# Will this change to a Trainium2 kernel pass its check?

The kernel runs 3 model parts in a row (stable3, qwenmoe, mobilellm) on the 8 cores of one Trainium2 chip. It is written with Tile and Bass and kept as a source tree under src/, which a build step joins into one file. The check builds it, runs it in the instruction-level simulator with the race detector on, and compares the outputs with a reference. The source before the change passes.

## The change

~~~diff
--- a/src/common/consts.py
+++ b/src/common/consts.py
@@ -6,7 +6,8 @@
 BUFFERS = [
     Buf("c.eye", (P,), BF, "setup", "end"),
     Buf("c.ones", (P,), BF, "setup", "end"),
-    Buf("c.rows", (16,), BF, "setup", "end"),
+    Buf("c.rows12", (12,), BF, "setup", "end", 96),
+    Buf("c.rows16", (16,), BF, "setup", "end"),
     Buf("c.dull", (512,), BF, "setup", "end"),
     Buf("c.who", (4,), F32, "setup", "end"),
     Buf("c.eps", (1,), F32, "setup", "end"),
@@ -22,9 +23,10 @@
     make_identity(nc, cx.eye[:])
     cx.ones = cx.arena.sb("c.ones")
     nc.vector.memset(cx.ones[:], 1.0)
-    cx.rows_of = cx.arena.sb("c.rows")
+    cx.rows_of = {n: cx.arena.sb(f"c.rows{n}") for n in (12, 16)}
     with nc.allow_low_precision(reason="one 1 and seven 0 per sum"):
-        nc.vector.tensor_reduce(cx.rows_of[:], cx.eye[:].rearrange("k (R p) -> k p R", p=16), AX.X, ALU.add)
+        for n, rows in cx.rows_of.items():
+            nc.vector.tensor_reduce(rows[:], cx.eye[: 8 * n, : 8 * n].rearrange("k (R p) -> k p R", p=n), AX.X, ALU.add)
     cx.dull = cx.arena.sb("c.dull")
     nc.vector.memset(cx.dull[:], 1.0)
     cx.eps = cx.arena.sb("c.eps")
--- a/src/common/exchange.py
+++ b/src/common/exchange.py
@@ -1,5 +1,4 @@
-from src.common.base import BF, CORES, GROUPS, Buf
-ROWS = 16
+from src.common.base import BF, CORES, GROUPS, P, Buf
 WORDS = {
     "scatter": dict(rearrange="R p S f -> S p R f"),
     "gather": dict(repeat="R p f -> S p R f"),
@@ -7,10 +6,10 @@
     "gather rows": dict(repeat="R p f -> S (R p) f"),
 }
 class Route:
-    def __init__(self, name, kind, shape, alone=False):
-        self.name, self.kind, self.shape, self.alone = name, kind, shape, alone
+    def __init__(self, name, kind, shape, alone=False, parts=P):
+        self.name, self.kind, self.shape, self.alone, self.parts = name, kind, shape, alone, parts
     def buffer(self):
-        return Buf(self.name, self.shape, BF, "setup", "end")
+        return Buf(self.name, self.shape, BF, "setup", "end", self.parts)
 class Exchange:
     def __init__(self, cx, stack, routes):
         self.cx, self.routes = cx, {r.name: (i, r) for i, r in enumerate(routes)}
@@ -29,5 +28,5 @@
     for r in range(CORES):
         cx.nc.tensor.matmul(bank, cx.eye[:], slots[:, r], start=r == 0, stop=last and r == CORES - 1, skip_group_check=not last)
 def fold_rows(cx, bank, slots, first=True):
-    cx.nc.tensor.matmul(bank, cx.rows_of[:], slots, start=first, stop=True, skip_group_check=not first)
+    cx.nc.tensor.matmul(bank, cx.rows_of[bank.shape[0]][:], slots, start=first, stop=True, skip_group_check=not first)
 
--- a/src/mobilellm/attend.py
+++ b/src/mobilellm/attend.py
@@ -1,6 +1,5 @@
 from src.common.base import ALU
 from src.common.softmax import softmax
-from src.common.views import strided
 from src.mobilellm.config import COUPLES, E, GROUPS, ROWS, S, SLOTS
 def scores(cx):
     bank = cx.arena.ps("m.scores")
@@ -30,16 +29,20 @@
 def values(cx):
     nc, a = cx.nc, cx.arena
     bank, vals = a.ps("m.mix"), cx.stream["m.vals"]
-    nc.tensor.matmul(bank[:], cx.m_vrows[:], cx.m_diag[:], start=True, stop=False, skip_group_check=True)
-    for i in range(SLOTS):
+    for i in range(0, SLOTS, 2):
         for q in range(GROUPS):
-            last = q == GROUPS - 1 and i == SLOTS - 1
-            w, rows = vals[:, q, E * i : E * (i + 1)], slice(12 * q, 12 * q + 12)
-            nc.tensor.matmul(bank[:, rows], w, cx.m_pT[:, i, q], start=False, stop=last, skip_group_check=True)
+            w, rows = vals[:, q, E * i : E * (i + 2)], slice(12 * q, 12 * q + 12)
+            first, last = i == 0 and q == 0, i == SLOTS - 2 and q == GROUPS - 1
+            nc.tensor.matmul(bank[:, :, rows], w, cx.m_pT[:, i : i + 2, q], start=first, stop=last, skip_group_check=True)
+            if first:
+                nc.tensor.matmul(bank[:64, 0], cx.m_vrows[:], cx.m_diag[:], start=False, stop=False, skip_group_check=True)
     cx.stream.retire("m.vals")
-    cx.m_mix, odd, moved = a.sb("m.mix"), a.sb("m.odd"), a.ps("m.odd")
-    nc.vector.tensor_copy(odd[:], strided(bank[:], 1, [[2, 4], [9, 12]]))
-    nc.vector.tensor_copy(cx.m_mix[:64], strided(bank[:], 0, [[2, 5], [9, 12]]))
-    nc.tensor.matmul(moved[64:], cx.eye[:64, :64], odd[:], start=True, stop=True)
-    nc.scalar.copy(cx.m_mix[64:, :4], moved[64:])
+    halves, whole, cx.m_mix = a.sb("m.halves"), a.ps("m.whole"), a.sb("m.mix")
+    for half in range(2):
+        p = slice(64 * half, 64 * half + 64)
+        nc.vector.tensor_copy(halves[p], bank[p, half].rearrange("p (b h) -> p h b", h=9))
+    nc.tensor.matmul(whole[:64], cx.m_eye2[:], halves[:, 0:9:2], start=True, stop=True)
+    nc.tensor.matmul(whole[64:, :4], cx.m_eye2[:], halves[:, 1:9:2], start=True, stop=True)
+    nc.vector.tensor_copy(cx.m_mix[:, :4], whole[:, :4])
+    nc.vector.tensor_copy(cx.m_mix[:64, 4], whole[:64, 4])
 
--- a/src/mobilellm/plan.py
+++ b/src/mobilellm/plan.py
@@ -7,10 +7,11 @@
     Buf("m.g", (2, J), BF, "prepare", "m.mlp"),
     Buf("m.cs", (2, 32), BF, "s.norm", "prepare"),
     Buf("m.rope", (2, 2, 128), BF, "prepare", "m.rotate"),
-    Buf("m.roll", (3, 64), BF, "prepare", "prepare"),
+    Buf("m.roll", (2, 64), BF, "prepare", "prepare"),
+    Buf("m.eye2", (64,), BF, "prepare", "m.values"),
     Buf("m.pick", (KV, ROWS), BF, "prepare", "m.newvals", 12),
     Buf("m.qblk", (COUPLES, ROWS), BF, "prepare", "m.scores"),
-    Buf("m.kT", (COUPLES, S + 2), BF, "m.keys", "m.scores"),
+    Buf("m.kT", (COUPLES, S + 2), BF, "m.qkv", "m.scores"),
     Buf("m.own", (J, 12), F32, "m.qkv", "m.oproj"),
     Buf("m.xg", (J, 12), BF, "m.qkv", "m.qkv"),
     Buf("m.sq", (J, 12), BF, "m.qkv", "m.qkv"),
@@ -24,7 +25,7 @@
     Buf("m.diag", (ROWS,), BF, "m.weights", "m.values", ROWS),
     Buf("m.mask", (ROWS,), BF, "prepare", "m.weights"),
     Buf("m.pT", (SLOTS, GROUPS, 12), BF, "m.weights", "m.values"),
-    Buf("m.odd", (4, 12), BF, "m.values", "m.values", 64),
+    Buf("m.halves", (9, 12), BF, "m.values", "m.values"),
     Buf("m.mix", (5, 12), BF, "m.values", "m.oproj"),
     Buf("x3.part", (J * 12,), BF, "m.oproj", "x3"),
     Buf("x3", (J, T), F32, "x3.take", "m.out"),
@@ -56,8 +57,8 @@
     Bank("m.scores", 4, (S + 2,), F32, ROWS),
     Bank("m.pT3", 3, (SLOTS // 2, ROWS), BF),
     Bank("m.pT1", 1, (SLOTS // 2, ROWS), BF),
-    Bank("m.mix", 0, (ROWS,), F32, 64),
-    Bank("m.odd", 3, (4, 12)),
+    Bank("m.mix", 0, (2, ROWS)),
+    Bank("m.whole", 3, (5, 12)),
     Bank("m.o", 5, (J, 12)),
     Bank("m.stats3", 3, (T,)),
     Bank("m.gate", 1, (M, T)),
--- a/src/mobilellm/prepare.py
+++ b/src/mobilellm/prepare.py
@@ -15,8 +15,8 @@
 def rope_matrix(cx):
     nc = cx.nc
     cx.m_rope = cx.arena.sb("m.rope")
-    roll = cx.arena.sb("m.roll")
-    eye, one, turned = roll[:, 0], roll[:, 1], roll[:, 2]
+    roll, cx.m_eye2 = cx.arena.sb("m.roll"), cx.arena.sb("m.eye2")
+    eye, one, turned = cx.m_eye2[:], roll[:, 0], roll[:, 1]
     nc.vector.tensor_tensor(eye, cx.eye[:, :64], cx.eye[:, 64:], ALU.add)
     for lo in (0, 32):
         to, back = slice(lo, lo + 32), slice(32 - lo, 64 - lo)
@@ -44,10 +44,12 @@
     for m in range(4):
         block = cx.m_mask[32 * m : 32 * m + 32].rearrange("p (q m g) -> p q m g", m=4, g=3)
         nc.gpsimd.memset(block[:, :, m], 1.0)
+def start_keys(cx):
+    cx.m_kT = cx.arena.sb("m.kT")
+    cx.nc.gpsimd.memset(cx.m_kT[64:, 16:], 0.0)
 def keys(cx):
     nc, a = cx.nc, cx.arena
-    cx.m_kT, raw = a.sb("m.kT"), cx.stream["m.keys"]
-    nc.gpsimd.memset(cx.m_kT[64:, 16:], 0.0)
+    raw = cx.stream["m.keys"]
     for u in range(5):
         bank, rows = a.ps(f"m.kT{1 + u % 2}"), 128 if u < 4 else 64
         for half in range(rows // 64):
--- a/src/qwenmoe/down.py
+++ b/src/qwenmoe/down.py
@@ -1,36 +1,37 @@
 from src.common.evac import spread
 from src.common.matmul import accumulate
 from src.qwenmoe.config import A, EXPERTS, J, NEXT_T, ROWS
-PLACES = [("q.y0", 0, 5), ("q.y1", 5, 4), ("q.y2", 9, 4), ("q.y3", 13, 3)]
-def _jobs(cx, e, c, blocks):
-    rows = ROWS[c]
-    w = cx.stream[f"q.down{e}{c}"][:rows]
-    for name, first, n in PLACES:
-        for j in range(first, first + n):
-            if j in blocks:
-                out, first_of_bank = cx.q_banks[name][:, j - first], e == 0 and c == 0 and j == first
-                yield out, w[:, 128 * j : 128 * (j + 1)], cx.q_hid[:rows, e, c], first_of_bank, e == EXPERTS - 1 and c == 2
-def down(cx):
-    cx.q_banks = {name: cx.arena.ps(name) for name, _, _ in PLACES}
-    for e in range(EXPERTS):
-        for c in range(3):
-            if (e, c) == (EXPERTS - 1, 2):
-                accumulate(cx, _jobs(cx, e, c, range(A)))
-                send_parts(cx)
-                accumulate(cx, _jobs(cx, e, c, range(A, J)))
-            else:
-                accumulate(cx, _jobs(cx, e, c, range(J)))
-            cx.stream.retire(f"q.down{e}{c}")
+PLACES = {"a": [("q.y0", 0, 5), ("q.y1", 5, 4)], "b": [("q.y2", 9, 4), ("q.y3", 13, 3)]}
+def _down(cx, part, experts):
+    first_column = 0 if part == "a" else 128 * A
+    for e in experts:
+        w = cx.stream[f"q.down{part}{e}"]
+        for c, rows in enumerate(ROWS):
+            accumulate(cx, [
+                (cx.q_banks[name][:, j - first], w[:rows, c, 128 * j - first_column : 128 * (j + 1) - first_column],
+                 cx.q_hid[:rows, e, c], e == 0 and c == 0 and j == first, e == EXPERTS - 1 and c == 2)
+                for name, first, n in PLACES[part]
+                for j in range(first, first + n)
+            ])
+        cx.stream.retire(f"q.down{part}{e}")
+def down_a(cx):
+    cx.q_banks = {name: cx.arena.ps(name) for name, _, _ in PLACES["a"]}
+    _down(cx, "a", range(EXPERTS))
 def send_parts(cx):
     part = cx.arena.sb("x2.part")
     view = part[:].rearrange("p (s h) (j t) -> p s h j t", h=2, t=12)
     spread(cx, [
         (view[:, :, h, first : first + n], cx.q_banks[name][:, :, :NEXT_T].rearrange("p j (s t) -> p s j t", s=4))
         for h in range(2)
-        for name, first, n in PLACES[:2]
+        for name, first, n in PLACES["a"]
     ])
     cx.x2_part = part
-def keep(cx):
-    cx.q_part = cx.arena.sb("q.part")
-    spread(cx, [(cx.q_part[:, first : first + n], cx.q_banks[name][:]) for name, first, n in PLACES])
+def keep(cx, part):
+    if part == "a":
+        cx.q_part = cx.arena.sb("q.part")
+    spread(cx, [(cx.q_part[:, first : first + n], cx.q_banks[name][:]) for name, first, n in PLACES[part]])
+def down_b(cx, experts):
+    if 0 in experts:
+        cx.q_banks.update({name: cx.arena.ps(name) for name, _, _ in PLACES["b"]})
+    _down(cx, "b", experts)
 
--- a/src/qwenmoe/gateup.py
+++ b/src/qwenmoe/gateup.py
@@ -1,19 +1,18 @@
 from src.common import glu
 from src.common.matmul import accumulate
 from src.qwenmoe.config import J, ROUTED, ROWS, STARTS
-from src.qwenmoe.plan import HALF
 def start(cx):
     cx.q_hid, cx.q_turn, cx.q_gu = cx.arena.sb("q.hid"), 0, {}
 def matmuls(cx, name, e):
     bank = cx.q_gu[name] = cx.arena.ps(f"q.gu{cx.q_turn % 3}")
     cx.q_turn += 1
     for j in range(J):
-        w = cx.stream[f"q.{name}{e}{j // HALF}"]
+        w = cx.stream[f"q.{name}{e}"]
         accumulate(cx, [
-            (bank[:rows, c], w[:, j % HALF, STARTS[c] : STARTS[c] + rows], cx.q_xg[:, j], j == 0 and c == 0, j == J - 1)
+            (bank[:rows, c], w[:, j, STARTS[c] : STARTS[c] + rows], cx.q_xg[:, j], j == 0 and c == 0, j == J - 1)
             for c, rows in enumerate(ROWS)
         ])
-    cx.stream.retire(f"q.{name}{e}0", f"q.{name}{e}1")
+    cx.stream.retire(f"q.{name}{e}")
 def unit(cx, e):
     tmp = cx.arena.sb(f"q.tmp{e % 2}")
     spans = ((slice(0, 2), ROWS[0]), (slice(2, 3), ROWS[2]))
--- a/src/qwenmoe/norm.py
+++ b/src/qwenmoe/norm.py
@@ -19,10 +19,13 @@
 def norm(cx):
     nc, a = cx.nc, cx.arena
     cx.q_xg, cx.q_sq = a.sb("q.xg"), a.sb("q.sq")
-    for j in range(0, J, 4):
-        g = cx.q_g[:, j : j + 4].unsqueeze(2).to_broadcast([128, 4, T])
-        nc.vector.tensor_tensor(cx.q_xg[:, j : j + 4], cx.x1[:, j : j + 4], g, ALU.mult)
-    nc.scalar.activation(cx.q_sq[:], cx.x1, ACT.Square)
+    banks = [a.ps(f"q.xT{b}") for b in (4, 5, 6, 7)]
+    for j in range(J):
+        nc.tensor.transpose(banks[j // 4][:, j % 4], cx.x1[:, j:D:J], cx.eye[:T, :T])
+    for i in range(4):
+        span, other = slice(4 * i, 4 * i + 4), slice(4 * (i ^ 1), 4 * (i ^ 1) + 4)
+        nc.vector.tensor_tensor(cx.q_xg[:, span], banks[i][:], cx.q_g[:, span].unsqueeze(2).to_broadcast([128, 4, T]), ALU.mult)
+        nc.scalar.activation(cx.q_sq[:, other], banks[i ^ 1][:], ACT.Square)
 def factors(cx):
     nc, a = cx.nc, cx.arena
     cx.q_r = r = a.sb("q.r")
--- a/src/qwenmoe/output.py
+++ b/src/qwenmoe/output.py
@@ -9,7 +9,7 @@
     cx.x2 = bank = cx.arena.ps("x2.sum")
     fold(cx, bank[:], cx.x2_slots, last=False)
     for j in range(A):
-        block = cx.y0[:, 128 * j : 128 * (j + 1)]
+        block = cx.x1[:, 128 * j : 128 * (j + 1)]
         cx.nc.tensor.matmul(bank[:, j], block, cx.q_pick[:], start=False, stop=j == A - 1, skip_group_check=True)
 def send_rest(cx):
     cx.y1_slots = cx.exchange.send("y1.slots", cx.q_part[:].rearrange("p j t -> p (j t)"))
@@ -23,7 +23,7 @@
 def rows(cx):
     y = cx.arena.sb("q.y")
     def place(i, n, bank):
-        out, x = (tile[:, 128 * i : 128 * (i + n)].rearrange("t (j p) -> t j p", p=128) for tile in (y, cx.y0))
+        out, x = (tile[:, 128 * i : 128 * (i + n)].rearrange("t (j p) -> t j p", p=128) for tile in (y, cx.x1))
         cx.nc.vector.tensor_tensor(out, bank, x, ALU.add)
     to_rows(cx, ["q.out6", "q.out7"], [cx.y1[:, j] for j in range(J)], 8, place)
     cx.nc.sync.dma_start(out=cx.outs[1][:, :], in_=y[:])
--- a/src/qwenmoe/plan.py
+++ b/src/qwenmoe/plan.py
@@ -1,7 +1,7 @@
 from src.common.base import BF, CORES, F32, Bank, Buf
 from src.common.exchange import Route
 from src.common.stream import Load, pieces
-from src.qwenmoe.config import A, D, EXPERTS, F, J, ROUTED, ROWS, STARTS, T
+from src.qwenmoe.config import A, D, EXPERTS, F, J, NEXT, ROUTED, STARTS, T
 BUFFERS = [
     Buf("q.gates", (ROUTED,), BF, "setup", "prepare", T),
     Buf("q.g", (J,), BF, "setup", "q.norm"),
@@ -11,9 +11,9 @@
     Buf("q.r", (EXPERTS, T), F32, "q.factors", "q.gateup3"),
     Buf("q.tmp0", (3, T), F32, "q.gateup0", "q.gateup3"),
     Buf("q.tmp1", (3, T), F32, "q.gateup0", "q.gateup3"),
-    Buf("q.hid", (EXPERTS, 3, T), BF, "q.norm", "q.down"),
+    Buf("q.hid", (EXPERTS, 3, T), BF, "q.norm", "q.downb1"),
     Buf("q.pick", (12,), BF, "prepare", "x2.take", T),
-    Buf("x2.part", (CORES, A * 12), BF, "q.down", "x2"),
+    Buf("x2.part", (CORES, A * 12), BF, "q.downa", "x2"),
     Buf("q.part", (J, T), BF, "q.keep", "y1.sum"),
     Buf("y1.mine", (J * T,), BF, "y1.sum", "y1.rows", 16),
     Buf("q.y", (D,), BF, "y1.rows", "end", T),
@@ -25,6 +25,7 @@
 ]
 BANKS = [
     Bank("q.gatesB", 6, (ROUTED, T)),
+    *[Bank(f"q.xT{b}", b, (4, T), BF) for b in (4, 5, 6, 7)],
     Bank("q.stats", 3, (T,)),
     *[Bank(f"q.gu{b}", b, (3, T)) for b in range(3)],
     Bank("q.y0", 4, (5, T)),
@@ -36,20 +37,22 @@
     Bank("q.out6", 6, (8, 128), BF, T),
     Bank("q.out7", 7, (8, 128), BF, T),
 ]
-HALF = J // 2
+PARTS = {"a": (0, NEXT), "b": (NEXT, D)}
 def gate_up_loads():
     for e in range(EXPERTS):
         for name in ("gate", "up"):
-            for half in range(2):
-                def source(ins, name=name, e=e, half=half):
-                    w = ins[f"qwenmoe_w_{name}"][e] if e < ROUTED else ins[f"qwenmoe_w_s{name[0]}"][:, :]
-                    return w.rearrange("(p j) f -> p j f", j=J)[:, HALF * half : HALF * (half + 1)]
-                yield Load(f"q.{name}{e}{half}", (HALF, F), pieces(128, HALF, HALF // 2, source))
-def down_loads():
-    for e in range(EXPERTS):
-        for c, rows in enumerate(ROWS):
-            def source(ins, e=e, c=c, rows=rows):
-                w = ins["qwenmoe_w_down"][e] if e < ROUTED else ins["qwenmoe_w_sd"][:, :]
-                return w[STARTS[c] : STARTS[c] + rows, :]
-            yield Load(f"q.down{e}{c}", (D,), pieces(rows, D, D, source))
+            def source(ins, name=name, e=e):
+                w = ins[f"qwenmoe_w_{name}"][e] if e < ROUTED else ins[f"qwenmoe_w_s{name[0]}"][:, :]
+                return w.rearrange("(p j) f -> p j f", j=J)
+            yield Load(f"q.{name}{e}", (J, F), pieces(128, J, 4 if e < 2 else J, source))
+def down_loads(part, experts):
+    lo, hi = PARTS[part]
+    for e in experts:
+        def rows(ins, e=e):
+            w = ins["qwenmoe_w_down"][e] if e < ROUTED else ins["qwenmoe_w_sd"][:, :]
+            return w[:, lo:hi]
+        yield Load(f"q.down{part}{e}", (3, hi - lo), [
+            (0, 128, lambda t: t[:, 0:2], lambda ins, rows=rows: rows(ins)[: STARTS[2]].rearrange("(c p) d -> p c d", p=128)),
+            (0, 96, lambda t: t[:, 2], lambda ins, rows=rows: rows(ins)[STARTS[2] :]),
+        ])
 
--- a/src/schedule.py
+++ b/src/schedule.py
@@ -29,11 +29,12 @@
     yield from s_plan.gate_up_loads()
     yield from s_plan.down_loads()
     yield from q_plan.gate_up_loads()
-    yield from q_plan.down_loads()
+    yield from q_plan.down_loads("a", range(4))
+    yield from m_plan.qkv_loads()
     yield from m_plan.key_loads()
-    yield from m_plan.qkv_loads()
     yield from m_plan.value_loads()
     yield from m_plan.out_loads()
+    yield from q_plan.down_loads("b", range(4))
     yield from m_plan.mlp_loads()
 HOLDS = {}
 def start_stream(cx):
@@ -48,7 +49,7 @@
 BANKS = [*consts.BANKS, *s_plan.BANKS, *q_plan.BANKS, *m_plan.BANKS]
 SCHEDULE = (
     ("setup", tables.log_exp, open_exchange, s_norm.load, q_norm.load, consts.setup, start_stream, partial(warm, count=80)),
-    ("s.norm", s_norm.norm, tables.silu, consts.identify, s_norm.residual, m_prepare.load),
+    ("s.norm", s_norm.norm, tables.silu, consts.identify, s_norm.pick, m_prepare.load),
     ("s.gateup", s_gateup.gateup),
     ("prepare", q_norm.prepare, m_prepare.gains, m_prepare.rope_matrix, m_prepare.picks, tables.log_exp),
     ("s.down", s_down.down),
@@ -58,15 +59,14 @@
     ("q.gateup0", partial(q_gateup.matmuls, name="up", e=0), partial(q_gateup.unit, e=0)),
     ("q.gateup1", partial(q_gateup.expert, e=1)),
     ("q.gateup2", partial(q_gateup.expert, e=2)),
-    ("s.out", s_output.rows),
     ("q.gateup3", partial(q_gateup.expert, e=3), tables.log_exp),
-    ("q.down", q_down.down),
+    ("q.downa", q_down.down_a, q_down.send_parts),
     ("x2", q_output.share),
-    ("q.keep", q_down.keep, q_output.send_rest),
+    ("q.keep", partial(q_down.keep, part="a")),
+    ("x2.take", q_output.take, partial(warm, count=3, columns=512, bank="warm7")),
+    ("m.qkv", m_prepare.start_keys, m_qkv.tokens, m_qkv.project),
+    ("m.rotate", m_qkv.rotate),
     ("m.keys", m_prepare.keys),
-    ("x2.take", q_output.take, partial(warm, count=3, columns=512, bank="warm7")),
-    ("m.qkv", m_qkv.tokens, m_qkv.project),
-    ("m.rotate", m_qkv.rotate),
     ("m.scores", m_attend.scores),
     ("m.newvals", m_qkv.new_values),
     ("m.softmax", m_attend.softmax_rows),
@@ -74,12 +74,15 @@
     ("m.values", m_attend.values),
     ("m.oproj", m_oproj.oproj),
     ("x3", m_oproj.share),
-    ("y1.sum", q_output.sum_rest),
+    ("q.downb0", partial(q_down.down_b, experts=(0, 1))),
+    ("q.downb1", partial(q_down.down_b, experts=(2, 3)), partial(q_down.keep, part="b")),
+    ("y1", q_output.send_rest),
     ("x3.take", m_oproj.take),
     ("m.mlp", m_mlp.norm, tables.silu, m_output.own, m_mlp.gateup, m_mlp.down),
     ("m.out", m_output.share),
-    ("y1.rows", s_output.rest_rows, q_output.rows),
+    ("y1.sum", q_output.sum_rest),
     ("m.sum", m_output.total),
+    ("y1.rows", s_output.store, q_output.rows),
     ("m.rows", m_output.rows),
     ("end",),
 )
--- a/src/stable3/config.py
+++ b/src/stable3/config.py
@@ -5,8 +5,8 @@
 CHUNKS = FULL + 1
 ROWS = [128] * FULL + [REST]
 NEXT = 2048
-A, B = NEXT // 128, (D - NEXT) // 128
-STEP = 4
+STEPS = [0, 10, 16, 20]
+BANKS = D // 512
 ALL = ("core_a", "core_b", "hbm")
 SPEC = {
     "stable3_w_gate": (None, ALL),
--- a/src/stable3/down.py
+++ b/src/stable3/down.py
@@ -1,22 +1,13 @@
 from src.common.evac import spread
-from src.common.matmul import accumulate
-from src.stable3.config import A, B, CHUNKS, NEXT, ROWS
-def _columns(w, j):
-    return w[:, j:NEXT:A] if j < A else w[:, NEXT + 128 * (j - A) : NEXT + 128 * (j - A + 1)]
-def _jobs(cx, c, banks, blocks):
-    rows = ROWS[c]
-    w = cx.stream[f"s.down{c}"][:rows]
-    return [
-        (banks[i // 4][:, i % 4], _columns(w, j), cx.s_hid[:rows, c], c == 0 and i % 4 == 0, c == CHUNKS - 1)
-        for i, j in enumerate(blocks)
-    ]
+from src.stable3.config import BANKS, CHUNKS, ROWS
 def down(cx):
-    a = cx.arena
-    banks, rest = [a.ps(f"s.y{i}") for i in range(4)], [a.ps("s.yb")]
-    for c in range(CHUNKS):
-        accumulate(cx, _jobs(cx, c, banks, range(A)))
-        accumulate(cx, _jobs(cx, c, rest, range(A, A + B)))
+    nc, a = cx.nc, cx.arena
+    banks = [a.ps(f"s.y{i}") for i in range(BANKS)]
+    for c, rows in enumerate(ROWS):
+        w = cx.stream[f"s.down{c}"]
+        for i, bank in enumerate(banks):
+            nc.tensor.matmul(bank[:], cx.s_hid[:rows, c], w[:rows, 512 * i : 512 * (i + 1)], start=c == 0, stop=c == CHUNKS - 1)
         cx.stream.retire(f"s.down{c}")
     cx.s_part = a.sb("s.part")
-    spread(cx, [(cx.s_part[:, 4 * i : 4 * i + 4], bank[:]) for i, bank in enumerate([*banks, *rest])])
+    spread(cx, [(cx.s_part[:, 512 * i : 512 * (i + 1)], bank[:]) for i, bank in enumerate(banks)])
 
--- a/src/stable3/gateup.py
+++ b/src/stable3/gateup.py
@@ -1,18 +1,18 @@
 from src.common import glu
 from src.common.matmul import accumulate
-from src.stable3.config import K, ROWS, STEP
+from src.stable3.config import K, ROWS, STEPS
 def gateup(cx):
     a, hT = cx.arena, cx.s_hT
     banks = {name: (a.ps(f"s.{name}0"), a.ps(f"s.{name}1")) for name in ("gate", "up")}
-    for k0 in range(0, K, STEP):
+    for lo, hi in zip(STEPS, STEPS[1:]):
         for name in ("gate", "up"):
-            w = cx.stream[f"s.{name}{k0}"]
-            for k in range(k0, k0 + STEP):
+            w = cx.stream[f"s.{name}{lo}"]
+            for k in range(lo, hi):
                 accumulate(cx, [
-                    (banks[name][c // 4][:rows, c % 4], w[:, k - k0, 128 * c : 128 * c + rows], hT[:, k], k == 0 and c % 4 == 0, k == K - 1)
+                    (banks[name][c // 4][:rows, c % 4], w[:, k - lo, 128 * c : 128 * c + rows], hT[:, k], k == 0 and c % 4 == 0, k == K - 1)
                     for c, rows in enumerate(ROWS)
                 ])
-            cx.stream.retire(f"s.{name}{k0}")
+            cx.stream.retire(f"s.{name}{lo}")
     tmp, hid = a.sb("s.tmp"), a.sb("s.hid")
     for b, span in ((0, slice(0, 4)), (1, slice(4, 6)), (1, slice(6, 7))):
         rows = 96 if span.start == 6 else 128
--- a/src/stable3/norm.py
+++ b/src/stable3/norm.py
@@ -1,7 +1,7 @@
 from concourse import bass
 from src.common.base import ACT, ALU
 from src.common.norms import rsqrt
-from src.stable3.config import A, B, D, K, NEXT, T
+from src.stable3.config import D, K, T
 def load(cx):
     nc, a = cx.nc, cx.arena
     cx.s_x = a.sb("s.x")
@@ -33,11 +33,7 @@
             else:
                 nc.vector.tensor_scalar(hT[:, k], bank[:, i], gb[:, 0, k : k + 1], gb[:, 1, k : k + 1], ALU.mult, ALU.add)
     cx.s_hT = hT
-def residual(cx):
-    nc = cx.nc
-    cx.s_own = cx.arena.sb("s.own")
-    first = cx.s_x[:, bass.ds(cx.pool_id * 256, 256)].rearrange("t (p j) -> t j p", j=A)
-    rest = cx.s_x[:, NEXT:].rearrange("t (j p) -> t j p", j=B)[:, :, bass.ds(cx.pool_id * 16, 16)]
-    nc.gpsimd.tensor_copy(cx.s_own[:, :A], first)
-    nc.gpsimd.tensor_copy(cx.s_own[:, A:], rest)
+def pick(cx):
+    cx.s_pick = cx.arena.sb("s.pick")
+    cx.nc.gpsimd.tensor_copy(cx.s_pick[:], cx.eye[:T, bass.ds(cx.pool_id * 12, 12)])
 
--- a/src/stable3/output.py
+++ b/src/stable3/output.py
@@ -1,31 +1,17 @@
 from src.common.evac import spread
 from src.common.exchange import fold_rows
-from src.stable3.config import A, B, NEXT, T
+from src.stable3.config import BANKS
 def share(cx):
     nc, a = cx.nc, cx.arena
-    slots = cx.exchange.send("x1.slots", cx.s_part[:].rearrange("p j t -> p (j t)"))
-    mine, banks = a.sb("x1.mine"), [a.ps(f"x1.sum{i}") for i in range(4)]
-    for j in range(A + B):
-        bank, k = banks[j // 5], j % 5
-        nc.tensor.matmul(bank[:, T * k : T * (k + 1)], cx.s_own[:, j], cx.eye[:T, :T], start=k == 0, stop=False, skip_group_check=True)
-    for i, bank in enumerate(banks):
-        fold_rows(cx, bank[:], slots[:, 480 * i : 480 * (i + 1)], first=False)
-    spread(cx, [(mine[:, 480 * i : 480 * (i + 1)], bank[:]) for i, bank in enumerate(banks)])
-    both = cx.exchange.send("x1", mine[:])[:].rearrange("p (j t) -> p j t", t=T)
-    cx.x1, cx.x1b = both[:, :A], both[:, A:]
-def rows(cx):
-    nc = cx.nc
-    cx.y0 = cx.arena.sb("s.y")
-    for half in range(2):
-        bank, p = cx.arena.ps(f"s.rows{4 + half}"), slice(64 * half, 64 * half + 64)
-        for j in range(A):
-            nc.tensor.transpose(bank[:, j], cx.x1[p, j], cx.eye[p, p])
-        out = cx.y0[:, 1024 * half : 1024 * (half + 1)].rearrange("t (p j) -> t p j", j=A)
-        (nc.scalar.copy if half else nc.vector.tensor_copy)(out, bank[:].rearrange("t j p -> t p j"))
-def rest_rows(cx):
-    bank = cx.arena.ps("s.rest")
-    for j in range(B):
-        cx.nc.tensor.transpose(bank[:, j], cx.x1b[:, j], cx.eye[:])
-    cx.nc.vector.tensor_copy(cx.y0[:, NEXT:].rearrange("t (j p) -> t j p", p=128), bank[:])
-    cx.nc.sync.dma_start(out=cx.outs[0][:, :], in_=cx.y0[:])
+    slots = cx.exchange.send("x1.slots", cx.s_part[:])
+    mine, banks = a.sb("x1.mine"), [a.ps(f"x1.sum{i}") for i in range(BANKS)]
+    cols = [slice(512 * i, 512 * (i + 1)) for i in range(BANKS)]
+    for bank, span in zip(banks, cols):
+        nc.tensor.matmul(bank[:], cx.s_pick[:], cx.s_x[:, span], start=True, stop=False, skip_group_check=True)
+    for bank, span in zip(banks, cols):
+        fold_rows(cx, bank[:], slots[:, span], first=False)
+    spread(cx, [(mine[:, span], bank[:]) for bank, span in zip(banks, cols)])
+    cx.x1 = cx.exchange.send("x1", mine[:])
+def store(cx):
+    cx.nc.sync.dma_start(out=cx.outs[0][:, :], in_=cx.x1[:])
 
--- a/src/stable3/plan.py
+++ b/src/stable3/plan.py
@@ -1,23 +1,23 @@
 from src.common.base import BF, F32, Bank, Buf
 from src.common.exchange import Route
 from src.common.stream import Load, pieces
-from src.stable3.config import A, B, CHUNKS, D, F, FULL, K, REST, STEP, T
+from src.stable3.config import BANKS as COUNT
+from src.stable3.config import CHUNKS, D, F, FULL, K, REST, STEPS, T
 BUFFERS = [
-    Buf("s.x", (D,), BF, "setup", "s.norm", T),
+    Buf("s.x", (D,), BF, "setup", "x1", T),
     Buf("s.xn", (D,), BF, "s.norm", "s.norm", T),
     Buf("s.stats", (5, 6), F32, "s.norm", "s.norm", T),
     Buf("s.moments", (4,), F32, "s.norm", "s.norm", T),
     Buf("s.gb", (2, K), BF, "setup", "s.norm"),
     Buf("s.gbf", (2, K), F32, "s.norm", "s.norm"),
-    Buf("s.own", (A + B, 16), BF, "s.norm", "x1", T),
+    Buf("s.pick", (12,), BF, "s.norm", "x1", T),
     Buf("s.hT", (K, T), BF, "s.norm", "s.gateup"),
     Buf("s.tmp", (CHUNKS, T), F32, "s.gateup", "s.gateup"),
     Buf("s.hid", (CHUNKS, T), BF, "s.gateup", "s.down"),
-    Buf("s.part", (A + B, T), BF, "s.down", "x1"),
-    Buf("x1.mine", ((A + B) * T,), BF, "x1", "x1", 16),
-    Buf("s.y", (D,), BF, "s.out", "y1.rows", T),
+    Buf("s.part", (D,), BF, "s.down", "x1", T),
+    Buf("x1.mine", (D,), BF, "x1", "x1", T // 8),
 ]
-ROUTES = [Route("x1.slots", "scatter rows", ((A + B) * T,)), Route("x1", "gather rows", ((A + B) * T,))]
+ROUTES = [Route("x1.slots", "scatter rows", (D,), parts=T), Route("x1", "gather rows", (D,), parts=T)]
 BANKS = [
     Bank("s.tr6", 6, (10, T), BF),
     Bank("s.tr7", 7, (10, T), BF),
@@ -25,22 +25,15 @@
     Bank("s.gate1", 1, (3, T)),
     Bank("s.up0", 2, (4, T)),
     Bank("s.up1", 3, (3, T)),
-    Bank("s.y0", 4, (4, T)),
-    Bank("s.y1", 5, (4, T)),
-    Bank("s.y2", 6, (4, T)),
-    Bank("s.y3", 7, (4, T)),
-    Bank("s.yb", 0, (4, T)),
-    *[Bank(f"x1.sum{i}", b, (480,), F32, 16) for i, b in enumerate((1, 2, 3, 4))],
-    Bank("s.rows4", 4, (A, 64), BF, T),
-    Bank("s.rows5", 5, (A, 64), BF, T),
-    Bank("s.rest", 7, (B, 128), BF, T),
+    *[Bank(f"s.y{i}", b, (512,), F32, T) for i, b in enumerate((4, 5, 6, 7, 0)[:COUNT])],
+    *[Bank(f"x1.sum{i}", b, (512,), F32, T // 8) for i, b in enumerate((1, 2, 3, 4, 5)[:COUNT])],
 ]
 def gate_up_loads():
-    for k in range(0, K, STEP):
+    for lo, hi in zip(STEPS, STEPS[1:]):
         for name in ("gate", "up"):
-            def source(ins, name=name, k=k):
-                return ins[f"stable3_w_{name}"][:, :].rearrange("(p k) f -> p k f", k=K)[:, k : k + STEP]
-            yield Load(f"s.{name}{k}", (STEP, F), pieces(128, STEP, STEP // 2, source))
+            def source(ins, name=name, lo=lo, hi=hi):
+                return ins[f"stable3_w_{name}"][:, :].rearrange("(p k) f -> p k f", k=K)[:, lo:hi]
+            yield Load(f"s.{name}{lo}", (hi - lo, F), pieces(128, hi - lo, hi - lo, source))
 def down_loads():
     for c in range(CHUNKS):
         rows = 128 if c < FULL else REST
~~~

## Review

The change reshapes the stable3 exchange into token rows, splits the qwenmoe down weights into two groups of loads, moves key and query orders, and renames PSUM banks. The first question is where SBUF placement, PSUM banks, the weight stream and the exchange are defined under src/common, so that each hazard can be followed to its deciding lines.

~~~text
$ grep -rnE '^class |^ *def ' src/common
src/common/transpose.py:1:def to_rows(cx, banks, blocks, per_bank, place):
src/common/warm.py:1:def warm(cx, count, columns=128, bank="warm1"):
src/common/base.py:12:class Buf:
src/common/base.py:13:    def __init__(self, name, shape, dtype, born, dies, parts=P):
src/common/base.py:16:    def bytes(self):
src/common/base.py:21:class Bank:
src/common/base.py:22:    def __init__(self, name, bank, shape, dtype=F32, parts=P):
src/common/arena.py:5:def pack(buffers, stages):
src/common/arena.py:8:    def rest(start, size, lo, hi):
src/common/arena.py:25:class Arena:
src/common/arena.py:26:    def __init__(self, tc, stack, buffers, banks, stages):
src/common/arena.py:34:    def tag(self, name):
src/common/arena.py:37:    def sb(self, name):
src/common/arena.py:40:    def ring(self, name, shape, dtype, offset, parts=P):
src/common/arena.py:42:    def ps(self, name):
src/common/stream.py:5:class Load:
src/common/stream.py:6:    def __init__(self, name, shape, pieces):
src/common/stream.py:9:    def bytes(self):
src/common/stream.py:14:def pieces(rows, total, step, source):
src/common/stream.py:18:class Stream:
src/common/stream.py:19:    def __init__(self, cx, loads):
src/common/stream.py:24:    def fits(self, start, size):
src/common/stream.py:26:    def advance(self):
src/common/stream.py:38:    def issue(self, load, start):
src/common/stream.py:47:    def __getitem__(self, name):
src/common/stream.py:50:    def retire(self, *names):
src/common/tables.py:1:def silu(cx):
src/common/tables.py:3:def log_exp(cx):
src/common/order.py:2:def after(cx, later, earlier, why):
src/common/evac.py:1:def spread(cx, jobs):
src/common/consts.py:15:def who_table():
src/common/consts.py:19:def setup(cx):
src/common/consts.py:32:def identify(cx):
src/common/matmul.py:1:def accumulate(cx, jobs):
src/common/exchange.py:9:class Route:
src/common/exchange.py:10:    def __init__(self, name, kind, shape, alone=False):
src/common/exchange.py:12:    def buffer(self):
src/common/exchange.py:14:class Exchange:
src/common/exchange.py:15:    def __init__(self, cx, stack, routes):
src/common/exchange.py:21:    def send(self, name, source):
(50 lines in all)
~~~

The listing placed SBUF packing in src/common/arena.py (pack at line 5, Arena at line 25), the weight stream in src/common/stream.py and the exchange in src/common/exchange.py. This reading asks how pack chooses offsets from the born and dies stages, and how banks are bound.

~~~text
$ cat -n src/common/arena.py | sed -n '1,60p'
1	from src.common.base import P
2	RING = 146 * 1024
3	TOTAL = 206 * 1024
4	BANK = 2048
5	def pack(buffers, stages):
6	    at = {s: i for i, s in enumerate(stages)}
7	    placed, where = [], {}
8	    def rest(start, size, lo, hi):
9	        latest = -1
10	        for off, length, first, last in placed:
11	            if off < start + size and start < off + length:
12	                if first <= hi and lo <= last:
13	                    return None
14	                latest = max(latest, last if last < lo else -1)
15	        return latest
16	    for b in sorted(buffers, key=lambda b: (b.dies != stages[-1], at[b.born], -b.bytes, b.name)):
17	        lo, hi = at[b.born], at[b.dies]
18	        starts = sorted({0, *(off + length for off, length, _, _ in placed)})
19	        options = [(rest(s, b.bytes, lo, hi), s) for s in starts if RING + s + b.bytes <= TOTAL]
20	        options = [o for o in options if o[0] is not None]
21	        assert options, f"SBUF plan: no room for {b.name}"
22	        where[b.name] = min(options)[1]
23	        placed.append((where[b.name], b.bytes, lo, hi))
24	    return where
25	class Arena:
26	    def __init__(self, tc, stack, buffers, banks, stages):
27	        self.sbuf = stack.enter_context(tc.sbuf_pool(name="arena", bufs=1))
28	        self.psum = stack.enter_context(tc.psum_pool(name="banks", bufs=1))
29	        self.buffers = {b.name: b for b in buffers}
30	        self.banks = {b.name: b for b in banks}
31	        assert len(self.buffers) == len(buffers) and len(self.banks) == len(banks)
32	        self.where = pack(buffers, stages)
33	        self.made = 0
34	    def tag(self, name):
35	        self.made += 1
36	        return f"{name}_{self.made}".replace(".", "_")
37	    def sb(self, name):
38	        b = self.buffers[name]
39	        return self.sbuf.tile([b.parts, *b.shape], b.dtype, offset=RING + self.where[name], name=self.tag(name))
40	    def ring(self, name, shape, dtype, offset, parts=P):
41	        return self.sbuf.tile([parts, *shape], dtype, offset=offset, name=self.tag(name))
42	    def ps(self, name):
43	        b = self.banks[name]
44	        return self.psum.tile([b.parts, *b.shape], b.dtype, offset=b.bank * BANK, name=self.tag(name))
~~~

The listing placed the Stream class from line 18 of src/common/stream.py on. This reading asks how loads get ring offsets, when advance stops, what retire frees, and in which queue order the weight transfers go out, since the change reorders loads and makes the down tiles three chunks wide.

~~~text
$ cat -n src/common/stream.py | sed -n '1,70p'
1	from src.common.arena import RING
2	from src.common.base import BF
3	from src.common.order import after
4	IN_FLIGHT = 5
5	class Load:
6	    def __init__(self, name, shape, pieces):
7	        self.name, self.shape, self.pieces, self.hold = name, tuple(shape), list(pieces), None
8	    @property
9	    def bytes(self):
10	        n = 2
11	        for d in self.shape:
12	            n *= d
13	        return -(-n // 32) * 32
14	def pieces(rows, total, step, source):
15	    for i in range(0, total, step):
16	        cut = slice(i, min(i + step, total))
17	        yield 0, rows, lambda t, cut=cut: t[:, cut], lambda ins, cut=cut: source(ins)[:, cut]
18	class Stream:
19	    def __init__(self, cx, loads):
20	        self.cx, self.loads, self.tiles = cx, loads, {}
21	        self.sems = [cx.tc.alloc_semaphore(f"stream{i}") for i in range(IN_FLIGHT)]
22	        self.next, self.live, self.head = 0, [], 0
23	        self.advance()
24	    def fits(self, start, size):
25	        return all(start + size <= a or b <= start for a, b, _ in self.live)
26	    def advance(self):
27	        while self.next < len(self.loads):
28	            load = self.loads[self.next]
29	            if load.hold and load.hold not in self.cx.exchange.arrivals:
30	                return
31	            start = self.head if self.head + load.bytes <= RING else 0
32	            if not self.fits(start, load.bytes):
33	                return
34	            self.live.append((start, start + load.bytes, load.name))
35	            self.head = start + load.bytes
36	            self.tiles[load.name] = self.issue(load, start)
37	            self.next += 1
38	    def issue(self, load, start):
39	        cx, sem = self.cx, self.sems[self.next % IN_FLIGHT]
40	        tile = cx.arena.ring(load.name, load.shape, BF, start)
41	        with cx.tc.tile_critical(done={(sem, 16 * len(load.pieces)): [tile]}, name=f"load {load.name}") as section:
42	            for lo, hi, view, source in load.pieces:
43	                cx.nc.sync.dma_start(out=view(tile[lo:hi]), in_=source(cx.ins)).then_inc(sem, 16)
44	        if load.hold:
45	            after(cx, section, cx.exchange.arrivals[load.hold], "the exchange has the DMA engines to itself")
46	        return tile
47	    def __getitem__(self, name):
48	        assert name in self.tiles, f"{name} is not loaded yet; live: {[n for _, _, n in self.live]}"
49	        return self.tiles[name]
50	    def retire(self, *names):
51	        for name in names:
52	            del self.tiles[name]
53	        self.live = [x for x in self.live if x[2] not in names]
54	        self.advance()
~~~

The listing placed Route and Exchange from line 9 of src/common/exchange.py on. This reading asks how a send picks its semaphore, its source and its destination.

~~~text
$ cat -n src/common/exchange.py | sed -n '1,40p'
1	from src.common.base import BF, CORES, GROUPS, Buf
2	ROWS = 16
3	WORDS = {
4	    "scatter": dict(rearrange="R p S f -> S p R f"),
5	    "gather": dict(repeat="R p f -> S p R f"),
6	    "scatter rows": dict(rearrange="R (S p) f -> S (R p) f"),
7	    "gather rows": dict(repeat="R p f -> S (R p) f"),
8	}
9	class Route:
10	    def __init__(self, name, kind, shape, alone=False):
11	        self.name, self.kind, self.shape, self.alone = name, kind, shape, alone
12	    def buffer(self):
13	        return Buf(self.name, self.shape, BF, "setup", "end")
14	class Exchange:
15	    def __init__(self, cx, stack, routes):
16	        self.cx, self.routes = cx, {r.name: (i, r) for i, r in enumerate(routes)}
17	        self.dests, self.arrivals = {r.name: cx.arena.sb(r.name) for r in routes}, {}
18	        self.handle = stack.enter_context(
19	            cx.tc.collective(replica_groups=GROUPS, shared_outs=[d[:] for d in self.dests.values()], sems=len(routes))
20	        )
21	    def send(self, name, source):
22	        i, route = self.routes[name]
23	        dest, sem = self.dests[name], self.handle.sems[i]
24	        n = self.handle.remote_dma_broadcast_einops(dest[:], source, remote_sem=sem, **WORDS[route.kind])
25	        self.arrivals[name] = self.handle.wait_inc(sem, n, acquire=[dest[:]], block_collective=route.alone)
26	        self.cx.stream.advance()
27	        return dest
28	def fold(cx, bank, slots, last=True):
29	    for r in range(CORES):
30	        cx.nc.tensor.matmul(bank, cx.eye[:], slots[:, r], start=r == 0, stop=last and r == CORES - 1, skip_group_check=not last)
31	def fold_rows(cx, bank, slots, first=True):
32	    cx.nc.tensor.matmul(bank, cx.rows_of[:], slots, start=first, stop=True, skip_group_check=not first)
~~~

Packing rests on the born and dies stages and the sizes of the buffers, with their names to break ties (arena.py lines 16 to 24); the stream reuses five semaphores over all loads (stream.py line 39); each send has its own semaphore (exchange.py lines 22 to 25). Hazards named: packing room, stream counts, ring reuse, PSUM bank sharing, 12-row sends, the m.mix start flag, the key order. Which stages does src/schedule.py list around the moved ones?

~~~text
$ cat -n src/schedule.py | sed -n '20,99p'
20	from src.stable3 import down as s_down
21	from src.stable3 import gateup as s_gateup
22	from src.stable3 import norm as s_norm
23	from src.stable3 import output as s_output
24	from src.stable3 import plan as s_plan
25	class Context:
26	    def __init__(self, tc, ins, outs):
27	        self.tc, self.nc, self.ins, self.outs = tc, tc.nc, ins, outs
28	def loads():
29	    yield from s_plan.gate_up_loads()
30	    yield from s_plan.down_loads()
31	    yield from q_plan.gate_up_loads()
32	    yield from q_plan.down_loads()
33	    yield from m_plan.key_loads()
34	    yield from m_plan.qkv_loads()
35	    yield from m_plan.value_loads()
36	    yield from m_plan.out_loads()
37	    yield from m_plan.mlp_loads()
38	HOLDS = {}
39	def start_stream(cx):
40	    every = list(loads())
41	    for load in every:
42	        load.hold = HOLDS.get(load.name)
43	    cx.stream = Stream(cx, every)
44	def open_exchange(cx):
45	    cx.exchange = Exchange(cx, cx.stack, ROUTES)
46	ROUTES = [*s_plan.ROUTES, *q_plan.ROUTES, *m_plan.ROUTES]
47	BUFFERS = [*consts.BUFFERS, *s_plan.BUFFERS, *q_plan.BUFFERS, *m_plan.BUFFERS, *(r.buffer() for r in ROUTES)]
48	BANKS = [*consts.BANKS, *s_plan.BANKS, *q_plan.BANKS, *m_plan.BANKS]
49	SCHEDULE = (
50	    ("setup", tables.log_exp, open_exchange, s_norm.load, q_norm.load, consts.setup, start_stream, partial(warm, count=80)),
51	    ("s.norm", s_norm.norm, tables.silu, consts.identify, s_norm.residual, m_prepare.load),
52	    ("s.gateup", s_gateup.gateup),
53	    ("prepare", q_norm.prepare, m_prepare.gains, m_prepare.rope_matrix, m_prepare.picks, tables.log_exp),
54	    ("s.down", s_down.down),
55	    ("x1", s_output.share),
56	    ("q.norm", q_norm.norm, q_gateup.start, partial(q_gateup.matmuls, name="gate", e=0)),
57	    ("q.factors", q_norm.factors, tables.silu),
58	    ("q.gateup0", partial(q_gateup.matmuls, name="up", e=0), partial(q_gateup.unit, e=0)),
59	    ("q.gateup1", partial(q_gateup.expert, e=1)),
60	    ("q.gateup2", partial(q_gateup.expert, e=2)),
61	    ("s.out", s_output.rows),
62	    ("q.gateup3", partial(q_gateup.expert, e=3), tables.log_exp),
63	    ("q.down", q_down.down),
64	    ("x2", q_output.share),
65	    ("q.keep", q_down.keep, q_output.send_rest),
66	    ("m.keys", m_prepare.keys),
67	    ("x2.take", q_output.take, partial(warm, count=3, columns=512, bank="warm7")),
68	    ("m.qkv", m_qkv.tokens, m_qkv.project),
69	    ("m.rotate", m_qkv.rotate),
70	    ("m.scores", m_attend.scores),
71	    ("m.newvals", m_qkv.new_values),
72	    ("m.softmax", m_attend.softmax_rows),
73	    ("m.weights", m_attend.weights),
74	    ("m.values", m_attend.values),
75	    ("m.oproj", m_oproj.oproj),
76	    ("x3", m_oproj.share),
77	    ("y1.sum", q_output.sum_rest),
78	    ("x3.take", m_oproj.take),
79	    ("m.mlp", m_mlp.norm, tables.silu, m_output.own, m_mlp.gateup, m_mlp.down),
80	    ("m.out", m_output.share),
81	    ("y1.rows", s_output.rest_rows, q_output.rows),
82	    ("m.sum", m_output.total),
83	    ("m.rows", m_output.rows),
84	    ("end",),
85	)
86	def run(tc, ins, outs):
87	    cx = Context(tc, ins, outs)
88	    with ExitStack() as cx.stack:
89	        cx.arena = Arena(tc, cx.stack, BUFFERS, BANKS, [stage for stage, *_ in SCHEDULE])
90	        cx.stack.enter_context(tc.manual_schedule())
91	        for _, *parts in SCHEDULE:
92	            for part in parts:
93	                part(cx)
~~~

The stage list is printed: lines 76 to 83 show y1.sum, m.mlp, m.out, y1.rows and m.sum in the order the change alters, and line 90 enters manual_schedule, so engine order likely follows program order. Open: bank sharing of the moved y1.sum, y1.rows and down_b with mobilellm banks, and packing. Which stages and banks do the mobilellm buffers use?

~~~text
$ cat -n src/mobilellm/plan.py | sed -n '1,80p'
1	from src.common.base import BF, CORES, F32, Bank, Buf
2	from src.common.exchange import Route
3	from src.common.stream import Load, pieces
4	from src.mobilellm.config import COUPLES, D, E, GROUPS, HID, J, KV, M, Q, ROWS, S, SLOTS, T
5	BUFFERS = [
6	    Buf("m.grows", (128,), BF, "s.norm", "prepare", 2 * J),
7	    Buf("m.g", (2, J), BF, "prepare", "m.mlp"),
8	    Buf("m.cs", (2, 32), BF, "s.norm", "prepare"),
9	    Buf("m.rope", (2, 2, 128), BF, "prepare", "m.rotate"),
10	    Buf("m.roll", (3, 64), BF, "prepare", "prepare"),
11	    Buf("m.pick", (KV, ROWS), BF, "prepare", "m.newvals", 12),
12	    Buf("m.qblk", (COUPLES, ROWS), BF, "prepare", "m.scores"),
13	    Buf("m.kT", (COUPLES, S + 2), BF, "m.keys", "m.scores"),
14	    Buf("m.own", (J, 12), F32, "m.qkv", "m.oproj"),
15	    Buf("m.xg", (J, 12), BF, "m.qkv", "m.qkv"),
16	    Buf("m.sq", (J, 12), BF, "m.qkv", "m.qkv"),
17	    Buf("m.r", (12,), F32, "m.qkv", "m.qkv"),
18	    Buf("m.qkv", (9, 12), BF, "prepare", "m.newvals"),
19	    Buf("m.v", (KV * E,), BF, "m.newvals", "m.newvals", 12),
20	    Buf("m.vrows", (E,), BF, "m.newvals", "m.values", ROWS),
21	    Buf("m.top", (4,), F32, "m.softmax", "m.weights", ROWS),
22	    Buf("m.exp", (S + 2,), BF, "m.softmax", "m.weights", ROWS),
23	    Buf("m.prob", (SLOTS, 4, 32), BF, "m.softmax", "m.weights", ROWS),
24	    Buf("m.diag", (ROWS,), BF, "m.weights", "m.values", ROWS),
25	    Buf("m.mask", (ROWS,), BF, "prepare", "m.weights"),
26	    Buf("m.pT", (SLOTS, GROUPS, 12), BF, "m.weights", "m.values"),
27	    Buf("m.odd", (4, 12), BF, "m.values", "m.values", 64),
28	    Buf("m.mix", (5, 12), BF, "m.values", "m.oproj"),
29	    Buf("x3.part", (J * 12,), BF, "m.oproj", "x3"),
30	    Buf("x3", (J, T), F32, "x3.take", "m.out"),
31	    Buf("m.xg3", (J, T), BF, "m.mlp", "m.mlp"),
32	    Buf("m.sq3", (J, T), BF, "m.mlp", "m.mlp"),
33	    Buf("m.r3", (T,), F32, "m.mlp", "m.mlp"),
34	    Buf("m.tmp", (M, T), F32, "m.mlp", "m.mlp"),
35	    Buf("m.hid", (M, T), BF, "m.mlp", "m.mlp"),
36	    Buf("m.part", (J, T), BF, "m.mlp", "m.sum"),
37	    Buf("y2.own", (J * 6,), F32, "m.mlp", "m.sum"),
38	    Buf("y2.mine", (J * 6,), BF, "m.sum", "m.rows"),
39	    Buf("m.y", (D,), BF, "m.rows", "end", T),
40	]
41	ROUTES = [
42	    Route("x3.slots", "gather", (CORES, J * 12), alone=True),
43	    Route("y2.slots", "scatter", (CORES, J * 6), alone=True),
44	    Route("y2", "gather", (CORES, J * 6)),
45	]
46	BANKS = [
47	    Bank("m.kT1", 1, (SLOTS, 128), BF),
48	    Bank("m.kT2", 2, (SLOTS, 128), BF),
49	    Bank("m.stats", 3, (12,)),
50	    Bank("m.gT", 6, (2 * J,), BF),
51	    Bank("m.qkv", 2, (9, 12)),
52	    Bank("m.v", 5, (KV * E,), BF, 12),
53	    Bank("m.newk", 1, (36,)),
54	    Bank("m.rope", 3, (ROWS,)),
55	    Bank("m.vrows", 5, (E,), F32, ROWS),
56	    Bank("m.scores", 4, (S + 2,), F32, ROWS),
57	    Bank("m.pT3", 3, (SLOTS // 2, ROWS), BF),
58	    Bank("m.pT1", 1, (SLOTS // 2, ROWS), BF),
59	    Bank("m.mix", 0, (ROWS,), F32, 64),
60	    Bank("m.odd", 3, (4, 12)),
61	    Bank("m.o", 5, (J, 12)),
62	    Bank("m.stats3", 3, (T,)),
63	    Bank("m.gate", 1, (M, T)),
64	    Bank("m.up", 2, (M, T)),
65	    Bank("m.down4", 4, (5, T)),
66	    Bank("m.down5", 5, (4, T)),
67	    Bank("y2.sum", 1, (J * 6,)),
68	    Bank("m.out0", 0, (8, 128), BF, T),
69	    Bank("m.out3", 3, (8, 128), BF, T),
70	]
71	def _rows(name):
72	    return lambda ins: ins[f"mobilellm_{name}"][:, :].rearrange("(j p) f -> p j f", p=128)
73	def _cache(name):
74	    def source(ins):
75	        flat = ins[f"mobilellm_{name}_past"][:, :, :, :].rearrange("b k s e -> (b k s e)")
76	        return flat.rearrange("(g q f) -> q g f", q=128, f=SLOTS * E)
77	    return source
78	def key_loads():
79	    yield Load("m.keys", (GROUPS, SLOTS * E), pieces(128, GROUPS, 3, _cache("k")))
80	def qkv_loads():
~~~

Lines 5 to 70 gave every mobilellm stage and bank: m.mix is bank 0, m.odd bank 3, y2.sum bank 1, and x3.slots and y2.slots are sent alone. Open: send counts for 12 rows, stream semaphore reuse, the start flag over a partly written bank. Where does lib/concourse define the broadcast, the collective wait and tile_critical's done counts?

~~~text
$ grep -rnE 'def (remote_dma_broadcast_einops|wait_inc|tile_critical|manual_schedule|collective|remote_dma_broadcast|alloc_semaphore|_check_done|matmul)\b|block_collective|pending.?zero|zero.?region' lib/concourse
(library or docs, not printed)
~~~

The grep pointed to lib/concourse/open_sends.py line 656 and to lib/concourse/tile.py lines 607 to 806 for the collective and wait_inc. The change moves the y1.slots send past the lone x3.slots send. What limits sends that no executed Pool wait has closed, according to tile.py?

~~~text
$ cat -n lib/concourse/tile.py | sed -n '598,677p'
(library or docs, not printed)
~~~

Those lines showed one collective's transfers and blocking waits held in program order on the Pool queue by a token, and a refusal tied to local_sem; line 24 of exchange.py passes no local_sem. For a send without local_sem they showed a wait for the previous send on the same DMA-complete semaphore. The earlier grep pointed to tile_critical at lib/concourse/tile_rust.pyi line 849. What does done guarantee when five stream semaphores are reused with other piece counts?

~~~text
$ cat -n lib/concourse/tile_rust.pyi | sed -n '849,925p'
(library or docs, not printed)
~~~

The stub gave only the signature with done and did not show what it guarantees over reused stream semaphores; that stays open. This grep asks two things of docs: how done values count on a shared semaphore, and what start=True does to the rest of a PSUM bank when a later matmul with start=False covers both written and unwritten columns.

~~~text
$ grep -rnE 'done=|tile_critical\(|start=(True|False)|start flag|pending.zero|accumulation group|skip_group_check' docs
(library or docs, not printed)
~~~

docs/trainium-docs/memories/02-psum.md (lines 13, 14, 135, 161) showed start=True clears a bank's bits in each quadrant it writes, bits are kept per quadrant and column, and later start=False writes add or overwrite accordingly. 02-tile.md line 147 says done values count from the section's entry, and that sections may share a semaphore. Next: who writes m_kT, reads x1, calls fold_rows, and which imports, banks and routes stand?

~~~text
$ grep -rnE 'm_kT|newk|a\.ps\(.m\.(qkv|rope|stats|v)|cx\.x1\b|cx\.y0|fold_rows\(|from src.qwenmoe.config|^NEXT|^A\b|Bank\("(y1|x2|q\.y)|Route\("' src
src/main.py:2:from src.qwenmoe.config import SPEC as Q_SPEC
src/qwenmoe/down.py:3:from src.qwenmoe.config import A, EXPERTS, J, NEXT_T, ROWS
src/qwenmoe/gateup.py:3:from src.qwenmoe.config import J, ROUTED, ROWS, STARTS
src/qwenmoe/norm.py:4:from src.qwenmoe.config import D, J, ROUTED, T
src/qwenmoe/norm.py:24:        nc.vector.tensor_tensor(cx.q_xg[:, j : j + 4], cx.x1[:, j : j + 4], g, ALU.mult)
src/qwenmoe/norm.py:25:    nc.scalar.activation(cx.q_sq[:], cx.x1, ACT.Square)
src/qwenmoe/config.py:7:NEXT_T, NEXT = 48, 1152
src/qwenmoe/config.py:8:A = NEXT // 128
src/qwenmoe/output.py:5:from src.qwenmoe.config import A, J, T
src/qwenmoe/output.py:12:        block = cx.y0[:, 128 * j : 128 * (j + 1)]
src/qwenmoe/output.py:20:        fold_rows(cx, bank[:], cx.y1_slots[:, 512 * i : 512 * (i + 1)])
src/qwenmoe/output.py:26:        out, x = (tile[:, 128 * i : 128 * (i + n)].rearrange("t (j p) -> t j p", p=128) for tile in (y, cx.y0))
src/qwenmoe/plan.py:4:from src.qwenmoe.config import A, D, EXPERTS, F, J, ROUTED, ROWS, STARTS, T
src/qwenmoe/plan.py:22:    Route("x2", "scatter", (CORES, A * 12), alone=True),
src/qwenmoe/plan.py:23:    Route("y1.slots", "scatter rows", (J * T,)),
src/qwenmoe/plan.py:24:    Route("y1", "gather rows", (J * T,)),
src/qwenmoe/plan.py:30:    Bank("q.y0", 4, (5, T)),
src/qwenmoe/plan.py:31:    Bank("q.y1", 5, (4, T)),
src/qwenmoe/plan.py:32:    Bank("q.y2", 6, (4, T)),
src/qwenmoe/plan.py:33:    Bank("q.y3", 7, (3, T)),
src/qwenmoe/plan.py:34:    Bank("x2.sum", 0, (A, 12)),
src/stable3/config.py:7:NEXT = 2048
src/stable3/config.py:8:A, B = NEXT // 128, (D - NEXT) // 128
src/stable3/output.py:12:        fold_rows(cx, bank[:], slots[:, 480 * i : 480 * (i + 1)], first=False)
src/stable3/output.py:15:    cx.x1, cx.x1b = both[:, :A], both[:, A:]
src/stable3/output.py:18:    cx.y0 = cx.arena.sb("s.y")
src/stable3/output.py:22:            nc.tensor.transpose(bank[:, j], cx.x1[p, j], cx.eye[p, p])
src/stable3/output.py:23:        out = cx.y0[:, 1024 * half : 1024 * (half + 1)].rearrange("t (p j) -> t p j", j=A)
src/stable3/output.py:29:    cx.nc.vector.tensor_copy(cx.y0[:, NEXT:].rearrange("t (j p) -> t j p", p=128), bank[:])
src/stable3/output.py:30:    cx.nc.sync.dma_start(out=cx.outs[0][:, :], in_=cx.y0[:])
src/stable3/plan.py:20:ROUTES = [Route("x1.slots", "scatter rows", ((A + B) * T,)), Route("x1", "gather rows", ((A + B) * T,))]
src/mobilellm/mlp.py:11:    row_rms(cx, cx.m_r3[:], a.ps("m.stats3")[:], cx.m_sq3, J, D)
src/mobilellm/plan.py:42:    Route("x3.slots", "gather", (CORES, J * 12), alone=True),
src/mobilellm/plan.py:43:    Route("y2.slots", "scatter", (CORES, J * 6), alone=True),
src/mobilellm/plan.py:44:    Route("y2", "gather", (CORES, J * 6)),
src/mobilellm/plan.py:53:    Bank("m.newk", 1, (36,)),
src/mobilellm/prepare.py:49:    cx.m_kT, raw = a.sb("m.kT"), cx.stream["m.keys"]
src/mobilellm/prepare.py:50:    nc.gpsimd.memset(cx.m_kT[64:, 16:], 0.0)
src/mobilellm/prepare.py:57:        out = cx.m_kT[:rows, 4 * u : 4 * u + 4, :S].rearrange("p m (i q) -> p m i q", i=SLOTS)
src/mobilellm/attend.py:8:        cx.nc.tensor.matmul(bank[:, : S + 1], cx.m_qblk[:, c], cx.m_kT[:, c, : S + 1], start=c == 0, stop=c == COUPLES - 1)
(47 lines in all)
~~~

The grep showed keys writing m_kT columns below S (prepare.py line 57), scores reading columns to S (attend.py line 8), qwenmoe norm importing D, and q.y2, q.y3 in banks 6, 7; it was cut before rotate. Does rotate write m_kT outside keys' columns, and is anything in banks 1 or 2 (plan.py lines 47, 48, 51, 53) read after keys now follows?

~~~text
$ cat -n src/mobilellm/qkv.py | sed -n '1,80p'
1	from src.common.base import ACT, ALU
2	from src.common.norms import row_rms
3	from src.common.views import strided
4	from src.mobilellm.config import D, E, G, J, KV, ROWS, S
5	def tokens(cx):
6	    nc, a = cx.nc, cx.arena
7	    cx.m_own, cx.m_xg, cx.m_sq = a.sb("m.own"), a.sb("m.xg"), a.sb("m.sq")
8	    nc.vector.tensor_tensor(cx.m_xg[:], cx.x2[:], cx.m_g[:, 0].unsqueeze(2).to_broadcast([128, J, 12]), ALU.mult)
9	    nc.scalar.activation(cx.m_sq[:], cx.x2[:], ACT.Square)
10	    nc.scalar.copy(cx.m_own[:], cx.x2[:])
11	def _weights(cx, m, j):
12	    name, lo, hi = [*[("q", 128 * i, 128 * i + 128) for i in range(4)], ("k", 0, 128), ("v", 0, 128), ("q", 512, 576), ("k", 128, 192), ("v", 128, 192)][m]
13	    return cx.stream[f"m.{name}"][:, j, lo:hi]
14	def project(cx):
15	    nc, a = cx.nc, cx.arena
16	    bank, cx.m_r = a.ps("m.qkv"), a.sb("m.r")
17	    for m in range(9):
18	        rows = 128 if m < 6 else 64
19	        for j in range(J):
20	            nc.tensor.matmul(bank[:rows, m], _weights(cx, m, j), cx.m_xg[:, j], start=j == 0, stop=j == J - 1)
21	        if m == 0:
22	            row_rms(cx, cx.m_r[:], a.ps("m.stats")[:], cx.m_sq, J, D)
23	    cx.stream.retire("m.q", "m.k", "m.v")
24	    for rows, span in ((128, slice(0, 6)), (64, slice(6, 9))):
25	        n = span.stop - span.start
26	        r = cx.m_r[:rows].unsqueeze(1).to_broadcast([rows, n, 12])
27	        nc.vector.tensor_tensor(cx.m_qkv[:rows, span], bank[:rows, span], r, ALU.mult)
28	QUERY_TURNS = [(slice(0, 4), 0, 0, [[2, 4], [9, 12]]), (slice(0, 4), 1, 1, [[2, 4], [9, 12]]), (slice(6, 7), 0, 8, [[9, 12]])]
29	KEY_TURNS = [(slice(4, 5), 0, 0, [[3, 12]]), (slice(4, 5), 1, 1, [[3, 12]]), (slice(7, 8), 0, 2, [[3, 12]])]
30	def rotate(cx):
31	    nc, a = cx.nc, cx.arena
32	    qbank, kbank = a.ps("m.rope"), a.ps("m.newk")
33	    for bank, which, turns in ((kbank, 1, KEY_TURNS), (qbank, 0, QUERY_TURNS)):
34	        for src, half, base, dims in turns:
35	            source = cx.m_qkv[:, src] if len(dims) == 2 else cx.m_qkv[:, src.start]
36	            nc.tensor.matmul(strided(bank[:], base, dims), cx.m_rope[:, which, half], source, start=True, stop=True)
37	    queries = cx.m_qblk[:].rearrange("p c r -> p (c r)")
38	    keys, width = cx.m_kT[:].rearrange("p c s -> p (c s)"), S + 2
39	    for half in range(2):
40	        p, n = slice(64 * half, 64 * half + 64), 5 - half
41	        nc.scalar.copy(strided(keys[p], S, [[4 * width, n], [width, 4]]), strided(kbank[p], 4 * half, [[8, n], [1, 4]]))
42	        out = strided(queries[p], 12 * half, [[4 * ROWS + 24, n], [ROWS + 3, 4], [1, G]])
43	        nc.vector.tensor_copy(out, strided(qbank[p], 12 * half, [[24, n], [3, 4], [1, G]]))
44	def new_values(cx):
45	    nc, a = cx.nc, cx.arena
46	    vbank, v = a.ps("m.v"), a.sb("m.v")
47	    nc.tensor.transpose(vbank[:, 0:128], cx.m_qkv[:, 5], cx.eye[:])
48	    nc.tensor.transpose(vbank[:, 128:192], cx.m_qkv[:64, 8], cx.eye[:64, :64])
49	    nc.scalar.copy(v[:], vbank[:])
50	    bank = a.ps("m.vrows")
51	    for kv in range(KV):
52	        nc.tensor.matmul(bank[:], cx.m_pick[:, kv], v[:, E * kv : E * (kv + 1)], start=kv == 0, stop=kv == KV - 1)
53	    cx.m_vrows = a.sb("m.vrows")
54	    nc.scalar.copy(cx.m_vrows[:], bank[:])
~~~

qkv.py lines 39 to 41 showed rotate writing m_kT at column S, with partitions 64 to 127 limited to four couple groups; lines 27 and 41 to 43 showed banks m.qkv and m.newk drained before keys. The broadcast's handling of 12-row slices and the exact packing were not read. Does the changed kernel match the reference with these two points open?

## Verdict

1. The change makes x1 token-major, splits qwenmoe down, delays y1 and runs keys after rotate.
2. m_kT: the memset came first before and still does through start_keys. keys writes columns below S (prepare.py line 57), rotate column S (qkv.py lines 39 to 41): no overwrite. qkv.py lines 27 and 41 to 43 drain m.qkv and m.newk before keys takes banks 1 and 2.
3. m.mix: diag on all columns opened the bank before. Now the first values matmul clears the bank on four quadrants; diag then adds to written columns of two quadrants and overwrites the rest (02-psum.md lines 14, 135, 161). The diagonal halves summed through m.eye2 give the same mix.
4. Bank sharing: q.y2 and q.y3 (banks 6, 7) are drained by keep b in q.downb1, before x3.take. y2.sum is bank 1; the bank of y1.sum was not seen.
5. Stream: loads and consumers change order alike; done counts follow len(pieces) (stream.py line 41) and may share semaphores (02-tile.md line 147). How the increments of two loads on one semaphore are kept apart was not read: open, likely unchanged.
6. Sends: each route keeps its own semaphore and returned count (exchange.py lines 23 to 25). x3.slots blocks on Pool before y1, on every core alike. Whether the broadcast accepts 12-row slices was not read; this risk weighs most, likely harmless.
7. Packing was not computed in full: likely room, since s.y disappears. The outcome is likely a pass.

Forecast: passes.

## The check

~~~text
tile_stack_stable3_qwenmoe_mobilellm.py: 37 modules, 1100 lines
Relative error of output 0 in the simulator: 3.004e-03
Relative error of output 1 in the simulator: 4.558e-03
Relative error of output 2 in the simulator: 5.968e-03
1 passed
~~~

## What the pass rests on

The run answered that the changed kernel passes, with relative errors of 3.004e-03, 4.558e-03 and 5.968e-03. The candidate guard is the order in values, where the first values matmul clears bank 0 ahead of the diag matmul. What do lines 155 to 175 of 02-psum.md, found by the earlier grep, say of a start=False matmul over another tensor's bits?

~~~text
$ cat -n docs/trainium-docs/memories/02-psum.md | sed -n '155,175p'
(library or docs, not printed)
~~~

Lines 166 to 173 showed that in the simulator skip_group_check takes a matmul out of the group check (line 169). A separate check (line 170) raises when start=False meets a set bit on bytes whose last writer was a different tensor. So a diag matmul issued ahead of the clearing one should meet old bits of bank 0. How do the values lines of the changed attend.py stand, word for word, in their order of issue?

~~~text
$ cat -n src/mobilellm/attend.py | sed -n '26,50p'
26	        mask = cx.m_mask[:].unsqueeze(1).to_broadcast([128, 3, ROWS])
27	        out = cx.m_pT[:, 3 * k : 3 * k + 3].rearrange("p i q c -> p i (q c)")
28	        nc.vector.tensor_tensor(out, bank[:], mask, ALU.mult)
29	def values(cx):
30	    nc, a = cx.nc, cx.arena
31	    bank, vals = a.ps("m.mix"), cx.stream["m.vals"]
32	    for i in range(0, SLOTS, 2):
33	        for q in range(GROUPS):
34	            w, rows = vals[:, q, E * i : E * (i + 2)], slice(12 * q, 12 * q + 12)
35	            first, last = i == 0 and q == 0, i == SLOTS - 2 and q == GROUPS - 1
36	            nc.tensor.matmul(bank[:, :, rows], w, cx.m_pT[:, i : i + 2, q], start=first, stop=last, skip_group_check=True)
37	            if first:
38	                nc.tensor.matmul(bank[:64, 0], cx.m_vrows[:], cx.m_diag[:], start=False, stop=False, skip_group_check=True)
39	    cx.stream.retire("m.vals")
40	    halves, whole, cx.m_mix = a.sb("m.halves"), a.ps("m.whole"), a.sb("m.mix")
41	    for half in range(2):
42	        p = slice(64 * half, 64 * half + 64)
43	        nc.vector.tensor_copy(halves[p], bank[p, half].rearrange("p (b h) -> p h b", h=9))
44	    nc.tensor.matmul(whole[:64], cx.m_eye2[:], halves[:, 0:9:2], start=True, stop=True)
45	    nc.tensor.matmul(whole[64:, :4], cx.m_eye2[:], halves[:, 1:9:2], start=True, stop=True)
46	    nc.vector.tensor_copy(cx.m_mix[:, :4], whole[:, :4])
47	    nc.vector.tensor_copy(cx.m_mix[:64, 4], whole[:64, 4])
~~~

The second question concerns the state of bank 0 before m.mix: qwenmoe/plan.py line 34 showed x2.sum there with A times 12 columns, the same 108 columns as ROWS if ROWS is 108. Which tiles does the whole of src place in bank 0, and what does the warm call near x2.take use?

~~~text
$ grep -rnE 'Bank\([^,]*, 0,|for i, b in enumerate|for b in range\(3\)|"warm|^ROWS|ROWS =|ROWS,|def sum_rest|ps\("x2|ps\("y1' src
src/qwenmoe/gateup.py:3:from src.qwenmoe.config import J, ROUTED, ROWS, STARTS
src/qwenmoe/config.py:5:ROWS = [128, 128, 96]
src/qwenmoe/output.py:9:    cx.x2 = bank = cx.arena.ps("x2.sum")
src/qwenmoe/output.py:16:def sum_rest(cx):
src/qwenmoe/plan.py:30:    *[Bank(f"q.gu{b}", b, (3, T)) for b in range(3)],
src/qwenmoe/plan.py:35:    Bank("x2.sum", 0, (A, 12)),
src/qwenmoe/plan.py:36:    *[Bank(f"y1.sum{i}", b, (512,), F32, 16) for i, b in enumerate((6, 7, 0))],
src/stable3/gateup.py:3:from src.stable3.config import K, ROWS, STEPS
src/stable3/config.py:6:ROWS = [128] * FULL + [REST]
src/stable3/plan.py:24:    Bank("s.gate0", 0, (4, T)),
src/stable3/plan.py:28:    *[Bank(f"s.y{i}", b, (512,), F32, T) for i, b in enumerate((4, 5, 6, 7, 0)[:COUNT])],
src/stable3/plan.py:29:    *[Bank(f"x1.sum{i}", b, (512,), F32, T // 8) for i, b in enumerate((1, 2, 3, 4, 5)[:COUNT])],
src/mobilellm/config.py:4:ROWS = B * KV * G
src/mobilellm/plan.py:4:from src.mobilellm.config import COUPLES, D, E, GROUPS, HID, J, KV, M, Q, ROWS, S, SLOTS, T
src/mobilellm/plan.py:25:    Buf("m.diag", (ROWS,), BF, "m.weights", "m.values", ROWS),
src/mobilellm/plan.py:26:    Buf("m.mask", (ROWS,), BF, "prepare", "m.weights"),
src/mobilellm/plan.py:55:    Bank("m.rope", 3, (ROWS,)),
src/mobilellm/plan.py:60:    Bank("m.mix", 0, (2, ROWS)),
src/mobilellm/plan.py:69:    Bank("m.out0", 0, (8, 128), BF, T),
src/mobilellm/attend.py:3:from src.mobilellm.config import COUPLES, E, GROUPS, ROWS, S, SLOTS
src/mobilellm/attend.py:13:    exp = cx.m_exp[:, :S].rearrange("r (i p) -> r i p", i=SLOTS).unsqueeze(2).to_broadcast([ROWS, SLOTS, 4, 32])
src/mobilellm/attend.py:21:        nc.tensor.transpose(banks[i // 3][:, i % 3], prob, cx.eye[:ROWS, :ROWS])
src/mobilellm/attend.py:24:    nc.vector.tensor_scalar(cx.m_diag[:], cx.eye[:ROWS, :ROWS], cx.m_top[:, 3:4], None, ALU.mult)
src/mobilellm/qkv.py:4:from src.mobilellm.config import D, E, G, J, KV, ROWS, S
src/schedule.py:66:    ("x2.take", q_output.take, partial(warm, count=3, columns=512, bank="warm7")),
src/common/warm.py:1:def warm(cx, count, columns=128, bank="warm1"):
src/common/consts.py:15:BANKS = [Bank("warm1", 1, (512,)), Bank("warm7", 7, (512,))]
~~~

attend.py lines 36 to 38 showed the first values matmul issued ahead of the diag matmul; the bank listing showed x2.sum and m.mix in bank 0, and the schedule puts x2.take ahead of m.values. Only the order of these two matmuls changes here, with every flag kept. Does the check fail at the diag matmul, and by which message?

The change's m.mix sum rests on the first values matmul (start=True, four quadrants) being issued before the diag matmul (start=False). It clears the bits that x2.sum likely left in bank 0 on the columns of bank[:64, 0]. With diag issued first, its bits are still set and the bytes belong to x2.sum, so the simulator should refuse to add onto them.

~~~diff
--- a/src/mobilellm/attend.py
+++ b/src/mobilellm/attend.py
@@ -33,9 +33,9 @@
         for q in range(GROUPS):
             w, rows = vals[:, q, E * i : E * (i + 2)], slice(12 * q, 12 * q + 12)
             first, last = i == 0 and q == 0, i == SLOTS - 2 and q == GROUPS - 1
-            nc.tensor.matmul(bank[:, :, rows], w, cx.m_pT[:, i : i + 2, q], start=first, stop=last, skip_group_check=True)
             if first:
                 nc.tensor.matmul(bank[:64, 0], cx.m_vrows[:], cx.m_diag[:], start=False, stop=False, skip_group_check=True)
+            nc.tensor.matmul(bank[:, :, rows], w, cx.m_pT[:, i : i + 2, q], start=first, stop=last, skip_group_check=True)
     cx.stream.retire("m.vals")
     halves, whole, cx.m_mix = a.sb("m.halves"), a.ps("m.whole"), a.sb("m.mix")
     for half in range(2):
~~~

Bad read: in the run, the diag matmul of attend.py should raise "potentially conflicting with" and name an x2.sum tile, because it would add onto bank 0 bytes that x2.sum last wrote.

~~~text
tile_stack_stable3_qwenmoe_mobilellm.py: 37 modules, 1100 lines
E   concourse.bass_interp.WorkerFailure: Worker process crashed during simulation: 1 (exit code 1), 2 (exit code 1), 3 (exit code 1), 4 (exit code 1), 5 (exit code 1), 6 (exit code 1), 7 (exit code 1), 8 (exit code 1)
E   Worker 1 raised RuntimeError: Attempt to read data for psum tensor m_mix_152_1781 (id: 51) accessed memory that's potentially conflicting with
E     - x2_sum_124_1524 (debug: Some(OpDebugInfo(OpDebugInfoData { op_name: None, tensorizer_id: None, filename: Some("tile_stack_stable3_qwenmoe_mobilellm.py"), lineno: Some(114), bass_funcname: Some("common_arena__Arena.ps"), kernel_name: Some("test_tile_stack_stable3_qwenmoe_mobilellm:timed_kernel"), 
E    [len(self.mem_ids) = 68]
E   caused by RuntimeError: in instruction I-1782: OpDebugInfo(OpDebugInfoData { op_name: None, tensorizer_id: None, filename: Some("tile_stack_stable3_qwenmoe_mobilellm.py"), lineno: Some(302), bass_funcname: Some("mobilellm_attend__values"), kernel_name: Some("test_tile_stack_stable3_qwenmoe_mobilellm:timed_kernel"), 
E   (The other workers' errors are in this exception's `raised`, and on stderr.)
1 failed
~~~

## Why

In src/mobilellm/attend.py, values issues the first values matmul with start=True over all 128 partitions of m.mix, then the diag matmul with start=False into bank[:64, 0]; the changed kernel passed so. src/qwenmoe/plan.py puts x2.sum in bank 0, src/mobilellm/plan.py m.mix. By 02-psum.md, in the simulator start=True clears the bank's bits on each quadrant touched, and a start=False matmul raises where the bit is set and the bytes were last written through a different tensor. With only these two swapped, worker 1 raised in values that m_mix accessed memory "potentially conflicting with" x2_sum. The runs isolate this order alone, not sends, stream, packing or key order. In the source before the change and the version that passed, the first matmul into m.mix had start=True; in the one that failed, start=False.

Read before the verdict: src/common/arena.py:1-60, src/common/stream.py:1-70, src/common/exchange.py:1-40, src/schedule.py:20-99, src/mobilellm/plan.py:1-80, lib/concourse/tile.py:598-677, lib/concourse/tile_rust.pyi:849-925, src/mobilellm/qkv.py:1-80.
